# Will this change to a Trainium2 kernel pass its check?

The kernel runs 3 model parts in a row (whispd, granmoe, helium) on the 8 cores of one Trainium2 chip. It is written with Tile and Bass and kept as a source tree under src/, which a build step joins into one file. The check builds it, runs it in the instruction-level simulator with the race detector on, and compares the outputs with a reference. The source before the change passes.

## The change

~~~diff
--- a/src/granmoe/loads.py
+++ b/src/granmoe/loads.py
@@ -19,5 +19,6 @@
         rows, step = k.ins["granmoe_w_down"][e].rearrange("(p c) n -> p c n", c=4), 1 if (e, "wd") in TRICKLE else 4
         for c in range(0, 4, step):
             out.append(Load(f"wd{e}.{c}", getattr(k.t, f"wd{e}")[:, c : c + step, :], rows[:, c : c + step, :], (), step == 1))
-    return out
+    early = next(i for i, load in enumerate(out) if load.name.startswith("wg2"))
+    return out[:early], out[early:]
 
--- a/src/helium/attend.py
+++ b/src/helium/attend.py
@@ -8,24 +8,24 @@
 from src.helium.qkv import sparse
 def scores(k):
     t = k.t
-    wait(k, k.pe, ("hel.dve", 4), ("hel.act", 5))
+    wait(k, k.pe, ("hel.dve", 5), ("hel.act", 5))
     out = k.ps[2][0:PAIRS, 0:KEYS]
     chain(k.pe, out, [(t.q_sparse[:, PAIRS * b : PAIRS * b + PAIRS], t.keys_t[:, b, 0:KEYS]) for b in range(B)], opens=True).then_inc(k.sem("hel.pe"), 1)
 def soft(k):
     t, d, out = k.t, k.sem("hel.dve"), k.ps[2][0:PAIRS, 0:KEYS]
     wait(k, k.dve, ("hel.pe", 7))
     softmax.negated_max(k.dve, t.hel_max[:], out).then_inc(d, 1)
-    wait(k, k.act, ("hel.dve", 5))
+    wait(k, k.act, ("hel.dve", 6))
     k.act.activation(out=t.weights[:], in_=out, func=FN.Exp, bias=t.hel_max[:, 0:1], accum_out=t.hel_sum[:]).then_inc(k.sem("hel.act"), 1)
     wait(k, k.dve, ("hel.act", 6))
     k.dve.reciprocal(out=t.hel_sum[:], in_=t.hel_sum[:]).then_inc(d, 1)
-    k.dve.wait_ge(d, 6)
+    k.dve.wait_ge(d, 7)
     k.dve.tensor_scalar(out=t.shares[:], in0=t.weights[:], scalar1=t.hel_sum[:, 0:1], scalar2=None, op0=MUL).then_inc(d, 1)
-    k.dve.wait_ge(d, 7)
+    k.dve.wait_ge(d, 8)
     k.dve.tensor_scalar(out=t.newest[:], in0=t.batch[:], scalar1=t.weights[:, E : E + 1], scalar2=t.hel_sum[:, 0:1], op0=MUL, op1=MUL).then_inc(d, 1)
 def turned(k):
     t = k.t
-    wait(k, k.pe, ("hel.dve", 8), ("hel.act", 3))
+    wait(k, k.pe, ("hel.dve", 9), ("hel.act", 3))
     turn(k.pe, [(k.pb[3][:, 0:PAIRS], t.shares[:, 0:E]), (k.pb[3][0:B, PAIRS : 2 * PAIRS], t.newest[:])], t.ident).then_inc(k.sem("hel.pe"), 1)
     wait(k, k.dve, ("hel.pe", 8))
     k.dve.tensor_copy(out=sparse(t.p_sparse), in_=k.pb[3][:, 0:PAIRS].rearrange("s (g b) -> s b g", g=2)[:, 0:B, :]).then_inc(k.sem("hel.dve"), 1)
@@ -33,17 +33,17 @@
 def mix(k, index):
     t = k.t
     need(k, k.pe, index, "v_cache")
-    wait(k, k.pe, ("hel.dve", 10))
+    wait(k, k.pe, ("hel.dve", 11))
     out = k.ps[4][0:PAIRS, 0:E]
     pairs = [(t.p_sparse[:, PAIRS * b : PAIRS * b + PAIRS], t.v_cache[:, b, :]) for b in range(B)]
     chain(k.pe, out, pairs + [(t.newest_t[:], t.qkv[:, 3 * E : 4 * E])], opens=True).then_inc(k.sem("hel.pe"), 1)
     wait(k, k.dve, ("hel.pe", 9))
     for g in range(2):
         k.dve.tensor_copy(out=t.mix_h[:, E * g : E * g + E], in_=out[32 * g : 32 * g + B, :]).then_inc(k.sem("hel.dve"), 1)
-    wait(k, k.pe, ("hel.dve", 12))
+    wait(k, k.pe, ("hel.dve", 13))
     turn(k.pe, [(k.pb[5][0:16, B * j : B * j + B], t.mix_h[:, j:256:16]) for j in range(16)], t.ident).then_inc(k.sem("hel.pe"), 1)
     wait(k, k.dve, ("hel.pe", 10))
     k.dve.tensor_copy(out=t.mix_ht[:], in_=k.pb[5][0:16, 0 : 16 * B]).then_inc(k.sem("hel.dve"), 1)
-    wait(k, k.pool, ("hel.dve", 13))
+    wait(k, k.pool, ("hel.dve", 14))
     exchange.gather(k, "mix_h", t.mix_hall[:].rearrange("p j b -> p (j b)"), t.mix_ht[:], "R e c -> S (R e) c")
 
--- a/src/helium/cache.py
+++ b/src/helium/cache.py
@@ -26,7 +26,7 @@
         dve.scalar_tensor_tensor(out=t.turn_all[:, out], in0=t.ident[:, src], scalar=t.turn_by[:, 2:3], in1=t.turned_cos[:, out], op0=MUL, op1=ADD).then_inc(d, 1)
 def keys(k, n, index):
     t, bank = k.t, k.pb[5 + n]
-    need(k, k.pe, index, "k_cache")
+    need(k, k.pe, index, f"k_cache.{n}")
     turn(k.pe, [(bank[:, E * i : E * i + E], t.k_cache[:, GROUP * n + i, :]) for i in range(GROUP)], t.ident).then_inc(k.sem("cache.turned"), 1)
     engine = k.act if n == 1 else k.dve
     wait(k, engine, ("cache.turned", n + 1), ("mlp.down", 2))
--- a/src/helium/fold.py
+++ /dev/null
@@ -1,18 +0,0 @@
-from src.common.kinds import ADD, FN, MUL
-from src.common.order import wait
-from src.common.stream import need
-from src.helium.config import CHUNKS
-def chunk(k, c, index):
-    t = k.t
-    if c == 0:
-        for h in (0, 1):
-            for n in ("q", "k", "v"):
-                for engine in (k.act, k.dve):
-                    need(k, engine, index, f"w{n}_h.{h}")
-        wait(k, k.act, ("rot.dve", 1))
-    wait(k, k.act, ("fold.dve", max(c - 1, 0)))
-    second = t.second[:, c % 2, :]
-    k.act.activation(out=second, in_=t.wqkv[:, CHUNKS + c, :], func=FN.Copy, scale=t.hel_gain[:, CHUNKS + c : CHUNKS + c + 1]).then_inc(k.sem("fold.act"), 1)
-    wait(k, k.dve, ("fold.act", c + 1), ("rot.dve", 1))
-    k.dve.scalar_tensor_tensor(out=t.wqkv[:, c, :], in0=t.wqkv[:, c, :], scalar=t.hel_gain[:, c : c + 1], in1=second, op0=MUL, op1=ADD).then_inc(k.sem("fold.dve"), 1)
-
--- a/src/helium/loads.py
+++ b/src/helium/loads.py
@@ -1,5 +1,6 @@
 from src.common.stream import Load
-READ = (("moe.turned", 2),)
+READ_OUT = (("heads.pe", 2), ("cq.pe", 1))
+READ_OUT2 = (("heads2.pe", 2),)
 def vectors(k):
     t = k.t
     rows = [(t.hel_gain_in[:].rearrange("p (h c) -> p h c", h=2), k.ins["helium_g_a"].rearrange("(h p c) -> p h c", h=2, c=8))]
@@ -7,17 +8,16 @@
         src = k.ins["helium_" + name].rearrange("o i -> i o")
         rows += [(out[odd:128:2, :], src) for odd in (0, 1)]
     return rows
+def cached_keys(k):
+    src = k.ins["helium_k_past"].rearrange("b o s e -> s (b o) e")
+    return [Load(f"k_cache.{n}", k.t.k_cache[:, 8 * n : 8 * n + 8, :], src[:, 8 * n : 8 * n + 8, :], READ_OUT + READ_OUT2, True) for n in range(3)]
 def weights(k):
-    t = k.t
-    wqkv = t.wqkv[:].rearrange("p (h c) n -> p h c n", h=2)
-    proj = lambda name: k.ins["helium_w_" + name].rearrange("(h p c) n -> p h c n", h=2, c=8)
-    cache = lambda name: k.ins[f"helium_{name}_past"].rearrange("b o s e -> s (b o) e")
-    out = []
-    for name, lo, hi in (("q", 0, 256), ("k", 256, 384), ("v", 384, 512)):
-        for h in range(2):
-            out.append(Load(f"w{name}_h.{h}", wqkv[:, h, :, lo:hi], proj(name)[:, h], READ))
-    out.append(Load("k_cache", t.k_cache[:], cache("k"), READ))
-    out.append(Load("v_cache", t.v_cache[:], cache("v"), READ))
-    out.append(Load("woh", t.woh[:], k.ins["helium_w_o"].rearrange("(p j) n -> p j n", j=16), READ))
+    t, out = k.t, []
+    for name in ("q", "k", "v"):
+        src = k.ins["helium_w_" + name].rearrange("(h p c) n -> p h c n", h=2, c=8)
+        dst = getattr(t, f"w{name}_h")[:].rearrange("p (h c) n -> p h c n", h=2)
+        out.append(Load(f"w{name}_h", dst, src, READ_OUT))
+    out.append(Load("v_cache", t.v_cache[:], k.ins["helium_v_past"].rearrange("b o s e -> s (b o) e"), READ_OUT2))
+    out.append(Load("woh", t.woh[:], k.ins["helium_w_o"].rearrange("(p j) n -> p j n", j=16), READ_OUT))
     return out
 
--- a/src/helium/output.py
+++ b/src/helium/output.py
@@ -6,7 +6,7 @@
 from src.helium.config import B
 def residual(k):
     t = k.t
-    wait(k, k.pe, ("hel.dve", 4))
+    wait(k, k.pe, ("hel.dve", 5))
     chain(k.pe, k.ps[6][0:B, 0:256], [(t.ident[0:B, 0:B], t.x2[:, ds(k.at.pe_column, 256)])], opens=True)
 def emit(k, index):
     t = k.t
@@ -15,6 +15,6 @@
     chain(k.pe, k.ps[6][0:B, 0:256], [(t.mix_hall[:, j, :], t.woh[:, j, :]) for j in range(16)]).then_inc(k.sem("hel.pe"), 1)
     wait(k, k.dve, ("hel.pe", 11))
     k.dve.tensor_copy(out=t.y_own[:], in_=k.ps[6][0:B, 0:256]).then_inc(k.sem("hel.dve"), 1)
-    wait(k, k.pool, ("hel.dve", 14))
+    wait(k, k.pool, ("hel.dve", 15))
     exchange.to_root(k, "y2", lambda rank: (t.y2[:, rank, :], t.y_own[:]))
 
--- a/src/helium/plan.py
+++ b/src/helium/plan.py
@@ -3,7 +3,9 @@
 from src.granmoe import plan as before
 from src.whispd import plan as whispd
 STREAM, _ = lay("stream", 0, [
-    ("wqkv", [128, 16, 512], BF16),
+    ("wq_h", [128, 16, 256], BF16),
+    ("wk_h", [128, 16, 128], BF16),
+    ("wv_h", [128, 16, 128], BF16),
     ("woh", [128, 16, 256], BF16),
     ("k_cache", [128, 24, 128], BF16),
     ("v_cache", [128, 24, 128], BF16),
@@ -28,7 +30,7 @@
     ("turn_all", [128, 128], BF16),
 ])
 LOW, LOW_END = lay("state", before.LOW_END, [
-    ("h_h", [128, 8, 24], BF16),
+    ("h_h", [128, 16, 24], BF16),
     ("squares", [128, 192], BF16),
     ("hel_rstd", [24, 1], F32),
     ("qkv", [24, 512], BF16),
@@ -40,7 +42,6 @@
     ("newest", [64, 24], BF16),
     ("newest_t", [24, 64], BF16),
 ])
-FAR, _ = lay("state", whispd.STATE_END, [("second", [128, 2, 512], BF16)])
 assert LOW_END <= whispd.AT["keys_c"]
-PLACES = STREAM + CONSTS + LOW + FAR
+PLACES = STREAM + CONSTS + LOW
 
--- a/src/helium/qkv.py
+++ b/src/helium/qkv.py
@@ -1,14 +1,19 @@
 from src.common.kinds import FN, MUL
 from src.common.matmul import chain
 from src.common.order import wait
+from src.common.stream import need
 from src.common.transpose import turn
 from src.helium import tokens
 from src.helium.config import B, CHUNKS, E, SCALE, STEP
-def project(k):
+def project(k, index):
     t, pe = k.t, k.pe
-    wait(k, pe, ("hel.dve", 1), ("fold.dve", CHUNKS))
-    for c in range(CHUNKS):
-        last = pe.matmul(k.ps[4][0:B, :], lhsT=t.h_h[:, c, :], rhs=t.wqkv[:, c, :], start=c == 0, stop=c == CHUNKS - 1, skip_group_check=True)
+    parts = ((t.wq_h, 0, 256), (t.wk_h, 256, 384), (t.wv_h, 384, 512))
+    for s in range(2 * CHUNKS):
+        wait(k, pe, ("hel.dve", s // CHUNKS + 1))
+        for n, (w, lo, hi) in enumerate(parts):
+            if s == 0:
+                need(k, pe, index, ("wq_h", "wk_h", "wv_h")[n])
+            last = pe.matmul(k.ps[4][0:B, lo:hi], lhsT=t.h_h[:, s, :], rhs=w[:, s, :], start=s == 0 and n == 0, stop=s == 2 * CHUNKS - 1, skip_group_check=True)
     last.then_inc(k.sem("hel.pe"), 1)
     tokens.factor(k)
     wait(k, k.dve, ("hel.pe", 2), ("hel.act", 3))
@@ -17,11 +22,11 @@
     return tensor[:].rearrange("p (b x) -> p b x", x=STEP)[:, :, 0:33:32]
 def rotate(k):
     t, pe = k.t, k.pe
-    wait(k, pe, ("hel.dve", 2), ("cache.copied_dve", 2), ("cache.copied", 1))
+    wait(k, pe, ("hel.dve", 3), ("cache.copied_dve", 2), ("cache.copied", 1))
     turn(pe, [(k.pb[5][:, B * i : B * i + B], t.qkv[:, E * i : E * i + E]) for i in range(3)], t.ident).then_inc(k.sem("hel.pe"), 1)
     wait(k, k.dve, ("hel.pe", 4))
     k.dve.tensor_copy(out=t.qk_t[:], in_=k.pb[5][:, 0 : 3 * B]).then_inc(k.sem("hel.dve"), 1)
-    wait(k, pe, ("hel.dve", 3), ("rot.dve", 8))
+    wait(k, pe, ("hel.dve", 4), ("rot.dve", 8))
     chain(pe, k.ps[6][:, 0:B], [(t.turn_all[:], t.qk_t[:, 0:B])], opens=True).then_inc(k.sem("hel.pe"), 1)
     chain(pe, k.ps[7][:, 0 : 2 * B], [(t.turn_all[:], t.qk_t[:, B : 3 * B])], opens=True).then_inc(k.sem("hel.pe"), 1)
     wait(k, k.dve, ("hel.pe", 5), ("cache.zero", 2))
--- a/src/helium/tokens.py
+++ b/src/helium/tokens.py
@@ -1,5 +1,5 @@
 from src.common import exchange
-from src.common.kinds import FN
+from src.common.kinds import FN, MUL
 from src.common.matmul import chain
 from src.common.order import wait
 from src.common.transpose import turn
@@ -9,8 +9,13 @@
     exchange.landed(k, k.pe, "x2")
     turn(k.pe, [(k.pb[2][:, B * c : B * c + B], t.x2[:, c:1024:CHUNKS]) for c in range(CHUNKS)], t.ident).then_inc(k.sem("hel.pe"), 1)
     wait(k, k.dve, ("hel.pe", 1))
-    k.dve.tensor_copy(out=t.h_h[:], in_=k.pb[2][:, 0 : CHUNKS * B].rearrange("p (c b) -> p c b", c=CHUNKS)).then_inc(k.sem("hel.dve"), 1)
-    wait(k, k.act, ("hel.dve", 1))
+    x = k.pb[2][:, 0 : CHUNKS * B].rearrange("p (c b) -> p c b", c=CHUNKS)
+    wait(k, k.dve, ("rot.dve", 1))
+    for h in range(2):
+        some = slice(CHUNKS * h, CHUNKS * h + CHUNKS)
+        gain = t.hel_gain[:, some].rearrange("p (c o) -> p c o", o=1).broadcast_to([128, CHUNKS, B])
+        k.dve.tensor_tensor(out=t.h_h[:, some, :], in0=x, in1=gain, op=MUL).then_inc(k.sem("hel.dve"), 1)
+    wait(k, k.act, ("hel.dve", 2))
     k.act.activation(out=t.squares[:], in_=k.pb[2][:, 0 : CHUNKS * B], func=FN.Square).then_inc(k.sem("hel.act"), 1)
 def factor(k):
     t = k.t
--- a/src/schedule.py
+++ b/src/schedule.py
@@ -3,13 +3,14 @@
 from src.granmoe import combine, experts
 from src.granmoe import loads as granmoe_loads
 from src.granmoe import tokens as granmoe_tokens
-from src.helium import attend, cache, fold, output
+from src.helium import attend, cache, output
 from src.helium import loads as helium_loads
 from src.helium import qkv as helium_qkv
 from src.helium import tokens as helium_tokens
 from src.whispd import biases, cross_attn, cross_kv, cross_q, handover, loads, mlp, norms, out_proj, qkv, self_attn
 def emit(k):
-    every = loads.weights(k) + granmoe_loads.weights(k) + helium_loads.weights(k)
+    early, late = granmoe_loads.weights(k)
+    every = loads.weights(k) + early + helium_loads.cached_keys(k) + late + helium_loads.weights(k)
     index = {load.name: i for i, load in enumerate(every)}
     enter(k, every)
     whispd(k, index)
@@ -88,7 +89,9 @@
     cache.rotation(k)
     cache.zeros(k)
     exchange.blank_elsewhere(k, k.t.y0_rest, k.t.y1, k.t.y2)
-    warm.spin(k, 60, bank=4)
+    for n in range(3):
+        cache.keys(k, n, index)
+    warm.spin(k, 16, bank=4)
     granmoe_tokens.turned(k)
     granmoe_tokens.factor(k)
     tables.silu(k)
@@ -97,19 +100,13 @@
     combine.part(k)
 def helium(k, index):
     tables.logs(k)
-    warm.spin(k, 20, bank=3)
+    warm.spin(k, 36, bank=3)
     combine.scatter_helium(k)
-    for n in range(3):
-        cache.keys(k, n, index)
-    for c in range(4):
-        fold.chunk(k, c, index)
     combine.gather_helium(k)
-    for c in range(4, 8):
-        fold.chunk(k, c, index)
-    warm.spin(k, 20, bank=4)
+    warm.spin(k, 36, bank=4)
     helium_tokens.emit(k)
     combine.scattered(k)
-    helium_qkv.project(k)
+    helium_qkv.project(k, index)
     helium_qkv.rotate(k)
     attend.scores(k)
     attend.soft(k)
--- a/src/whispd/loads.py
+++ b/src/whispd/loads.py
@@ -21,7 +21,7 @@
     w, src, n = getattr(k.t, dst), k.ins["whispd_" + name].rearrange("(p c) n -> p c n", c=6), 6 // pieces
     return [Load(f"{dst}.{i}", w[:, n * i : n * i + n, :], src[:, n * i : n * i + n, :], after if i == 0 else (), trickle) for i in range(pieces)]
 def weights(k):
-    mem = k.ins["whispd_mem"].rearrange("(i p) d -> p i d", p=128)
+    mem = k.ins["whispd_mem"].rearrange("(p i) d -> p i d", p=128)
     down = k.ins["whispd_w_down"].rearrange("(m p) n -> p m n", p=128)
     mem = [Load(f"mem.{a}", k.t.mem[:, a:b, :], mem[:, a:b, :]) for a, b in ((0, 1), (1, 3), (3, 6))]
     heads = (("heads", 32), ("heads.left", 32))
~~~

## Review

The diff moves the helium key loads ahead of the late granmoe loads, drops fold, splits wqkv into three tiles, and moves cache.keys into an earlier phase. Question from the diff's hunk in src/schedule.py: what stands before and after the moved cache.keys on the engines, and which calls use banks 2 to 7 around it?

~~~text
$ cat -n src/schedule.py | sed -n '1,80p'
1	from src.common import consts, exchange, stream, tables, vectors, warm
2	from src.common.order import wait
3	from src.granmoe import combine, experts
4	from src.granmoe import loads as granmoe_loads
5	from src.granmoe import tokens as granmoe_tokens
6	from src.helium import attend, cache, fold, output
7	from src.helium import loads as helium_loads
8	from src.helium import qkv as helium_qkv
9	from src.helium import tokens as helium_tokens
10	from src.whispd import biases, cross_attn, cross_kv, cross_q, handover, loads, mlp, norms, out_proj, qkv, self_attn
11	def emit(k):
12	    every = loads.weights(k) + granmoe_loads.weights(k) + helium_loads.weights(k)
13	    index = {load.name: i for i, load in enumerate(every)}
14	    enter(k, every)
15	    whispd(k, index)
16	    granmoe(k, index)
17	    helium(k, index)
18	    settle(k)
19	def enter(k, every):
20	    vectors.fetch(k, k.sp, "kv", loads.group(k, "kv"))
21	    stream.issue(k, every)
22	    tables.logs(k)
23	    k.locate()
24	    consts.emit(k)
25	    exchange.meet(k)
26	    for name in ("gain", "qkv", "cross", "mlp"):
27	        vectors.fetch(k, k.pool, name, loads.group(k, name))
28	    vectors.fetch(k, k.pool, "granmoe", granmoe_loads.vectors(k))
29	    vectors.fetch(k, k.pool, "helium", helium_loads.vectors(k))
30	def whispd(k, index):
31	    t = k.t
32	    k.pe.wait_ge(k.sem("consts.pool"), 1)
33	    warm.spin(k, 40)
34	    wait(k, k.pe, ("vec.kv", 32), ("consts.dve", 2))
35	    norms.statistics(k, index)
36	    biases.emit(k, 0)
37	    norms.normalize(k)
38	    cross_kv.turned(k, 0, index)
39	    cross_kv.lifted(k, 0)
40	    for i in range(cross_kv.OWN):
41	        if i + 1 < cross_kv.OWN:
42	            cross_kv.turned(k, i + 1, index)
43	            cross_kv.lifted(k, i + 1)
44	        cross_kv.products(k, i, index)
45	        cross_kv.copies(k, i)
46	        if i == 2:
47	            norms.turn_in(k)
48	        if i == 4:
49	            wait(k, k.pe, ("vec.qkv", 48), ("ln_a.hi", 3))
50	            qkv.seed(k)
51	            biases.emit(k, 1)
52	        if i in (3, 5):
53	            cross_kv.piece(k, i // 4)
54	    qkv.emit(k, index)
55	    self_attn.scores(k)
56	    warm.spin(k, 6)
57	    self_attn.maxima(k)
58	    self_attn.shift(k)
59	    warm.spin(k, 8)
60	    self_attn.mix(k)
61	    warm.spin(k, 8)
62	    self_attn.turned(k)
63	    out_proj.gather(k, "heads", t.mix_t, t.mix_all, ("self.dve", 5))
64	    out_proj.seed_x(k, index)
65	    norms.other_gains(k)
66	    cross_q.seed(k)
67	    warm.spin(k, 24)
68	    out_proj.project(k, "heads", index, "wo", 2, t.mix_all)
69	    norms.before_cross(k, meanwhile=lambda: warm.spin(k, 30))
70	    cross_q.emit(k, index)
71	    out_proj.seed_bias(k)
72	    cross_attn.emit(k)
73	    cross_attn.finish(k)
74	    out_proj.gather(k, "heads2", t.mix_t2, t.mix_all2, ("cross.mix_t", 1))
75	    mlp.seed(k)
76	    warm.spin(k, 30, bank=3)
77	    consts.emit_folds(k)
78	    out_proj.project(k, "heads2", index, "wco", 6, t.mix_all2)
79	    norms.before_mlp(k, meanwhile=lambda: warm.spin(k, 30, bank=3))
80	    tables.gelu(k)
~~~

Lines 1-80 end before the moved call, so they did not show its neighbours; they show granmoe after whispd and one stream.issue over the whole list at line 21. Question, following the diff's hunk at line 88: what stands on the engines around the new place of cache.keys, through the experts and to the end of helium?

~~~text
$ cat -n src/schedule.py | sed -n '80,135p'
80	    tables.gelu(k)
81	    mlp.up(k, index)
82	    mlp.quarter(k)
83	    tables.logs(k)
84	    mlp.down(k, index)
85	    handover.emit(k)
86	def granmoe(k, index):
87	    granmoe_tokens.gain(k)
88	    cache.rotation(k)
89	    cache.zeros(k)
90	    exchange.blank_elsewhere(k, k.t.y0_rest, k.t.y1, k.t.y2)
91	    warm.spin(k, 60, bank=4)
92	    granmoe_tokens.turned(k)
93	    granmoe_tokens.factor(k)
94	    tables.silu(k)
95	    granmoe_tokens.eighth(k)
96	    experts.emit(k, index)
97	    combine.part(k)
98	def helium(k, index):
99	    tables.logs(k)
100	    warm.spin(k, 20, bank=3)
101	    combine.scatter_helium(k)
102	    for n in range(3):
103	        cache.keys(k, n, index)
104	    for c in range(4):
105	        fold.chunk(k, c, index)
106	    combine.gather_helium(k)
107	    for c in range(4, 8):
108	        fold.chunk(k, c, index)
109	    warm.spin(k, 20, bank=4)
110	    helium_tokens.emit(k)
111	    combine.scattered(k)
112	    helium_qkv.project(k)
113	    helium_qkv.rotate(k)
114	    attend.scores(k)
115	    attend.soft(k)
116	    combine.output(k)
117	    warm.spin(k, 16, bank=4)
118	    attend.turned(k)
119	    attend.mix(k, index)
120	    output.residual(k)
121	    warm.spin(k, 30, bank=7)
122	    output.emit(k, index)
123	def settle(k):
124	    exchange.landed(k, k.pool, "meet")
125	    sent = {"meet": 16, "heads": 32, "kv.in0": 16, "kv.in1": 16, "heads2": 32, "slices": 32, "x2_in": 16, "x2": 16, "y1_in": 16, "mix_h": 16, "y1": 8}
126	    exchange.left(k, k.pool, *sent.items())
127	    exchange.left_by_some(k, "y0", 64, handover.READERS)
128	    exchange.left_by_some(k, "y0_rest", 8, handover.OTHERS)
129	    exchange.at_root(k, ("y0_rest", 24), ("y1", 64))
130	    exchange.left(k, k.pool, ("y2", 8))
131	    exchange.at_root(k, ("y2", 64))
~~~

The diff's hunk, set into lines 86-98, puts cache.keys between blank_elsewhere and granmoe_tokens.turned, ahead of experts.emit. Following the diff's bank expression in src/helium/cache.py: which banks do granmoe and helium code open, and could banks 5, 6 and 7 of the key transposes meet another user between transpose and copy?

~~~text
$ grep -rnE '(k\.p[sb]\[|bank)' src
src/main.py:15:    slab, banks = arena.slab(nc)
src/main.py:16:    with slab, banks as psum:
src/schedule.py:76:    warm.spin(k, 30, bank=3)
src/schedule.py:79:    norms.before_mlp(k, meanwhile=lambda: warm.spin(k, 30, bank=3))
src/schedule.py:91:    warm.spin(k, 60, bank=4)
src/schedule.py:100:    warm.spin(k, 20, bank=3)
src/schedule.py:109:    warm.spin(k, 20, bank=4)
src/schedule.py:117:    warm.spin(k, 16, bank=4)
src/schedule.py:121:    warm.spin(k, 30, bank=7)
src/common/warm.py:1:def spin(k, count, bank=7):
src/common/warm.py:3:        k.pe.matmul(k.ps[bank][:, 0:128], lhsT=k.t.ident[:], rhs=k.t.ident[:], start=True, stop=True, skip_group_check=True)
src/common/warm.py:4:def spin_beside(k, count, bank, first):
src/common/warm.py:6:        k.pe.matmul(k.ps[bank][0:96, first : first + 128], lhsT=k.t.ident[:, 0:96], rhs=k.t.ident[:], start=False, stop=True, skip_group_check=True)
src/common/arena.py:26:def banks(psum):
src/common/arena.py:34:        nc.psum_tensor("banks", [128, 8 * 512], F32),
src/common/context.py:9:        self.ps, self.pb = arena.banks(psum)
src/common/prenorm.py:27:def normalize_banks(k, name, tile):
src/common/prenorm.py:35:def transposed(k, name, m, gain, bias, bank, out, ready_at):
src/common/prenorm.py:40:            dst = k.pb[bank + part]
src/common/prenorm.py:46:        src = k.pb[bank][:, c * rows : (c + 1) * rows]
src/common/prenorm.py:50:        src = k.pb[bank + 1][:, (c - 3) * rows : (c - 2) * rows]
src/common/prenorm.py:52:def residual(k, name, tile, gain, bias, bank, out, meanwhile):
src/common/prenorm.py:54:    normalize_banks(k, name, tile)
src/common/prenorm.py:56:    transposed(k, name, 1, gain, bias, bank, out, [[(name + ".dve", 5), (name + ".act", 3)]])
src/whispd/cross_attn.py:13:    bank = k.ps[2 + r % RING]
src/whispd/cross_attn.py:21:    chain(k.pe, bank[0:ROWS, :].rearrange("q (i r) -> q i r", i=4), [(t.queries_c[0:E, h, :], t.keys_c[0:E, 4 * j : 4 * j + 4, h, :])], opens=True).then_inc(k.sem("cross.s"), 1)
src/whispd/cross_attn.py:23:    softmax.negated_max(k.dve, t.neg9[:, r : r + 1], bank[0:ROWS, :]).then_inc(k.sem("cross.max"), 1)
src/whispd/cross_attn.py:30:    src = k.ps[4][E : E + 1, h * 96 : h * 96 + 96]
src/whispd/cross_attn.py:34:    k.act.copy(out=k.t.queries_c[E : E + 1, h, :], in_=k.ps[4][E : E + 1, h * 96 : h * 96 + 96]).then_inc(k.sem("cross.row"), 1)
src/whispd/cross_attn.py:37:    bank = k.ps[SHIFTED[u % 2]]
src/whispd/cross_attn.py:41:        last = k.pe.matmul(bank[:, i * 96 : i * 96 + 96], lhsT=t.keys_c[:, 4 * j + i, h, :], rhs=t.queries_c[:, h, :], start=i == 0, stop=True, skip_group_check=True)
src/whispd/cross_attn.py:45:    softmax.weights(k.act, out, bank[:, 0:384].rearrange("r (i q) -> r i q", i=4), SCALE).then_inc(k.sem("cross.exp"), 1)
src/whispd/cross_attn.py:51:        last = chain(k.pe, k.ps[6][0:ROWS, h * WIDE : h * WIDE + WIDE], [(t.probs_c[:, h, i, :], t.values_c[:, i, h, :])], opens=h == 0 and i == 0)
src/whispd/cross_attn.py:82:    mixed = k.ps[6][0:ROWS, 0 : HEADS * WIDE].rearrange("q (h e) -> q h e", h=HEADS)
src/whispd/cross_attn.py:85:    turn(k.pe, [(k.pb[2][0:32, j * 96 : j * 96 + 96], t.mixed[:, j:192:6]) for j in range(6)], t.ident).then_inc(k.sem("cross.turned"), 1)
src/whispd/cross_attn.py:87:    k.dve.tensor_copy(out=t.mix_t2[:], in_=k.pb[2][0:32, 0:576]).then_inc(k.sem("cross.mix_t"), 1)
src/whispd/cross_q.py:9:    for i, (out, cols) in enumerate(pair_and_third(k.ps[4], 96)):
src/whispd/cross_q.py:12:    t, ps = k.t, k.ps[4]
src/whispd/cross_kv.py:16:    turn(k.pe, [(k.pb[7][:, c * 128 : c * 128 + 128], t.mem[:, i, c:768:6]) for c in range(6)], t.ident).then_inc(k.sem("kv.turned"), 1)
src/whispd/cross_kv.py:20:    k.act.copy(out=t.mem_t[:, i % 2], in_=k.pb[7][:, 0:768].rearrange("p (c r) -> p c r", c=6)).then_inc(k.sem("kv.mem_t"), 1)
(133 lines in all)
~~~

The schedule gives the order but not the load queue behaviour. Following stream.issue at src/schedule.py line 21 and Load and need in the diff: how does src/common/stream.py queue the loads, what do the after and trickle fields mean, and can one load block those behind it?

~~~text
$ cat -n src/common/stream.py | sed -n '1,60p'
1	RING, TRICKLE = 8, 3
2	class Load:
3	    def __init__(self, name, dst, src, after=(), trickle=False):
4	        self.name, self.dst, self.src, self.after, self.trickle = name, dst, src, after, trickle
5	def slot(k, i):
6	    return k.sem(f"stream.{i % RING}")
7	def complete(k, engine, i):
8	    engine.wait_ge(slot(k, i), 16 * (i // RING + 1))
9	def issue(k, loads):
10	    for i, load in enumerate(loads):
11	        for name, count in load.after:
12	            k.sp.wait_ge(k.sem(name), count)
13	        ahead = i - (TRICKLE if load.trickle else RING)
14	        if ahead >= 0:
15	            complete(k, k.sp, ahead)
16	        if load.trickle and i >= RING:
17	            complete(k, k.sp, i - RING)
18	        k.sp.dma_start(out=load.dst, in_=load.src).then_inc(slot(k, i), 16)
19	def need(k, engine, index, name):
20	    complete(k, engine, index[name])
~~~

In src/common/stream.py lines 9-18 one SP queue issues loads in order and a load's after-waits hold back those behind it. The bank list was cut before granmoe and helium, so bank sharing stays unanswered. Hazards: stream bytes, early loads' waits, banks, semaphore counts. Question, from src/helium/plan.py in the diff: where does each plan.py place its tiles?

~~~text
$ grep -rnE '(lay\(|^    \("[a-z_0-9]+", \[.*(STREAM|stream)|PLACES|END|AT\[|def lay|\("w[a-z_0-9]*", \[)' src
src/main.py:17:        k = Context(tc, ins, psum, shared.PLACES + whispd_plan.PLACES + granmoe_plan.PLACES + helium_plan.PLACES)
src/common/arena.py:5:FIRST, END = 16512, 229344
src/common/arena.py:11:assert FIRST + _at <= END, FIRST + _at
src/common/arena.py:12:def lay(region, start, rows):
src/common/arena.py:33:        nc.sbuf_tensor("slab", [128, END - FIRST], mybir.dt.uint8),
src/common/plan.py:3:PLACES, END = lay("consts", 0, [
src/whispd/plan.py:4:STREAM, _ = lay("stream", 0, [
src/whispd/plan.py:5:    ("wq", [128, 6, 192], BF16),
src/whispd/plan.py:6:    ("wk", [128, 6, 192], BF16),
src/whispd/plan.py:7:    ("wv", [128, 6, 192], BF16),
src/whispd/plan.py:9:    ("wck", [128, 6, 192], BF16),
src/whispd/plan.py:10:    ("wcv", [128, 6, 192], BF16),
src/whispd/plan.py:11:    ("wo", [128, 6, 768], BF16),
src/whispd/plan.py:12:    ("wcq", [128, 6, 192], BF16),
src/whispd/plan.py:13:    ("wco", [128, 6, 768], BF16),
src/whispd/plan.py:14:    ("wup", [128, 6, 768], BF16),
src/whispd/plan.py:15:    ("wdown", [128, 6, 768], BF16),
src/whispd/plan.py:17:CONSTS, CONSTS_END = lay("consts", shared.END, [
src/whispd/plan.py:24:STATE, STATE_END = lay("state", 0, [
src/whispd/plan.py:52:OVER_X, _ = lay("state", AT["x"], [("probs_c", [128, 3, 12, 96], BF16)])
src/whispd/plan.py:53:OVER_PROBS, _ = lay("state", AT["x"], [("quarter_x", [96, 768], F32)])
src/whispd/plan.py:54:OVER_KEYS, _ = lay("state", AT["keys_c"], [
src/whispd/plan.py:58:OWN, OVER_END = lay("state", AT["keys_c"] + 7680, [("own", [24, 768], BF16)])
src/whispd/plan.py:60:assert OVER_END <= AT["values_c"]
src/whispd/plan.py:61:OVER_MEM, _ = lay("state", AT["mem_t"] + 1536, [("y0_rest", [64, 768], BF16)])
src/whispd/plan.py:62:PLACES = STREAM + CONSTS + STATE + OWN + OVER_MEM + OVER_X + OVER_PROBS + OVER_KEYS
src/granmoe/plan.py:4:EXPERTS, _ = lay("experts", 0, [(f"{n}{e}", [128, 4, 1024] if n == "wd" else [128, 8, 512], BF16) for e in range(4) for n in ("wg", "wu", "wd")])
src/granmoe/plan.py:5:CONSTS, CONSTS_END = lay("consts", before.CONSTS_END, [
src/granmoe/plan.py:14:LOW, LOW_END = lay("state", 0, [
src/granmoe/plan.py:21:assert LOW_END <= before.AT["keys_c"]
src/granmoe/plan.py:22:HIGH, HIGH_END = lay("state", before.AT["keys_c"], [
src/granmoe/plan.py:27:assert HIGH_END <= before.AT["keys_c"] + 7680
src/granmoe/plan.py:28:FAR, FAR_END = lay("state", before.AT["values_c"], [
src/granmoe/plan.py:33:assert FAR_END <= before.AT["mem_t"] + 1536
src/granmoe/plan.py:34:PLACES = EXPERTS + CONSTS + LOW + HIGH + FAR
src/helium/plan.py:5:STREAM, _ = lay("stream", 0, [
src/helium/plan.py:6:    ("wqkv", [128, 16, 512], BF16),
src/helium/plan.py:7:    ("woh", [128, 16, 256], BF16),
src/helium/plan.py:21:CONSTS, _ = lay("consts", before.CONSTS_END, [
src/helium/plan.py:30:LOW, LOW_END = lay("state", before.LOW_END, [
(44 lines in all)
~~~

src/common/stream.py lines 9-18 show that the load queue is one SP order. Following the first diff hunk: which names, destinations and after-waits do the granmoe weight loads carry, and do loads ahead of the key loads wait on semaphores that fire only after cache.keys on the PE?

~~~text
$ cat -n src/granmoe/loads.py | sed -n '1,25p'
1	from src.common.stream import Load
2	from src.granmoe.config import BLOCKS, EXPERTS
3	def vectors(k):
4	    gain = k.ins["granmoe_g_m"]
5	    rows = [(k.t.moe_gain_in[:, s : s + n], gain[f : f + 128 * n].rearrange("(p c) -> p c", c=n)) for s, f, n in BLOCKS]
6	    return rows + [(k.t.gates[:], k.ins["granmoe_gates"][:, :])]
7	GATES = {(1, "wu"): [("heads2", 32), ("heads2.left", 32)], (2, "wg"): [("y0", 48)]}
8	TRICKLE = ((1, "wg"),)
9	def weights(k):
10	    out = []
11	    for e in range(EXPERTS):
12	        for short, name in (("wg", "gate"), ("wu", "up")):
13	            src, dst, trickle = k.ins["granmoe_w_" + name], getattr(k.t, f"{short}{e}"), (e, short) in TRICKLE
14	            for s, f, n in BLOCKS:
15	                rows, step = src[e, f : f + 128 * n, :].rearrange("(p c) n -> p c n", c=n), 2 if trickle else n
16	                for c in range(0, n, step):
17	                    after = GATES.get((e, short), ()) if s + c == 0 else ()
18	                    out.append(Load(f"{short}{e}.{s + c}", dst[:, s + c : s + c + step, :], rows[:, c : c + step, :], after, trickle))
19	        rows, step = k.ins["granmoe_w_down"][e].rearrange("(p c) n -> p c n", c=4), 1 if (e, "wd") in TRICKLE else 4
20	        for c in range(0, 4, step):
21	            out.append(Load(f"wd{e}.{c}", getattr(k.t, f"wd{e}")[:, c : c + step, :], rows[:, c : c + step, :], (), step == 1))
22	    return out
~~~

src/granmoe/loads.py line 7 gates wg2 on y0 48, so the key loads stand ahead of that gate, behind wu1's heads2 gates; plan tile sizes under stream remain open. Following src/schedule.py line 96 and the bank hazard: which PSUM banks does experts.emit open, and does it wait on the key copies?

~~~text
$ cat -n src/granmoe/experts.py | sed -n '1,70p'
1	from src.common import exchange
2	from src.common.kinds import FN, MUL
3	from src.common.matmul import chain
4	from src.common.order import wait
5	from src.common.stream import need
6	from src.common.transpose import turn
7	from src.granmoe import tokens
8	from src.granmoe.config import EXPERTS
9	from src.granmoe.loads import TRICKLE
10	def block(e, matrix, slot):
11	    return slot // 2 * 2 if (e, matrix) in TRICKLE else (0, 0, 2, 2, 2, 2, 6, 6)[slot]
12	def products(k, e, slots, index):
13	    t, ring, order = k.t, e % 2, tokens.ORDER
14	    seen = {(w, block(e, w, slot)) for w in ("wg", "wu") for slot in order[: order.index(slots[0])]}
15	    for slot in slots:
16	        if e == 0:
17	            tokens.ready(k, k.pe, slot)
18	        for w, bank, done, used in (("wg", 4, "moe.g", "moe.silu"), ("wu", 6, "moe.u", "moe.hid")):
19	            if slot == order[0] and e >= 2:
20	                wait(k, k.pe, (used, e - 1))
21	            if (w, block(e, w, slot)) not in seen:
22	                need(k, k.pe, index, f"{w}{e}.{block(e, w, slot)}")
23	                seen.add((w, block(e, w, slot)))
24	            last = k.pe.matmul(k.ps[bank + ring][:, :], lhsT=t.h_m[:, slot, :], rhs=getattr(t, f"{w}{e}")[:, slot, :], start=slot == order[0], stop=slot == order[-1], skip_group_check=True)
25	            if slot == order[-1]:
26	                last.then_inc(k.sem(done), 1)
27	def hidden(k, e):
28	    t, ring = k.t, e % 2
29	    wait(k, k.act, ("moe.g", e + 1), ("moe.hid", max(e - 1, 0)), ("moe.rs", 2))
30	    k.act.activation(out=t.silu[:, ring, :], in_=k.ps[4 + ring][:, :], func=FN.Silu, scale=t.moe_rstd[:, 0:1]).then_inc(k.sem("moe.silu"), 1)
31	    wait(k, k.dve, ("moe.u", e + 1), ("moe.silu", e + 1), ("moe.t", max(e - 1, 0)), ("moe.gated", 1))
32	    k.dve.scalar_tensor_tensor(out=t.hidden[:, ring, :], in0=k.ps[6 + ring][:, :], scalar=t.gated[:, e : e + 1], in1=t.silu[:, ring, :], op0=MUL, op1=MUL).then_inc(k.sem("moe.hid"), 1)
33	def turned(k, e):
34	    t, ring = k.t, e % 2
35	    wait(k, k.pe, ("moe.hid", e + 1), ("moe.hid_t", max(e - 1, 0)))
36	    turn(k.pe, [(k.pb[2 + ring][:, 128 * c : 128 * c + 128], t.hidden[:, ring, c:512:4]) for c in range(4)], t.ident).then_inc(k.sem("moe.t"), 1)
37	    wait(k, k.dve, ("moe.t", e + 1))
38	    if e == 0:
39	        exchange.left(k, k.dve, ("slices", 32), ("heads", 32), ("heads2", 32))
40	    k.dve.tensor_copy(out=t.hidden_t[:, ring], in_=k.pb[2 + ring][:, 0:512].rearrange("f (c t) -> f c t", c=4)).then_inc(k.sem("moe.hid_t"), 1)
41	def down(k, e, index):
42	    t = k.t
43	    for c in range(4) if (e, "wd") in TRICKLE else (0,):
44	        need(k, k.pe, index, f"wd{e}.{c}")
45	    wait(k, k.pe, ("moe.hid_t", e + 1))
46	    for n in (0, 1):
47	        last = chain(k.pe, k.ps[n][:, :], [(t.hidden_t[:, e % 2, c, :], getattr(t, f"wd{e}")[:, c, 512 * n : 512 * n + 512]) for c in range(4)], opens=e == 0)
48	        if e == EXPERTS - 1:
49	            last.then_inc(k.sem("moe.y"), 1)
50	def emit(k, index):
51	    order = tokens.ORDER
52	    products(k, 0, order, index)
53	    hidden(k, 0)
54	    for e in range(1, EXPERTS):
55	        products(k, e, order[:5], index)
56	        turned(k, e - 1)
57	        products(k, e, order[5:], index)
58	        hidden(k, e)
59	        down(k, e - 1, index)
60	    turned(k, EXPERTS - 1)
61	    down(k, EXPERTS - 1, index)
~~~

The granmoe loads showed the order, not the key transposes. Following the diff hunk at line 26 of src/helium/cache.py: which banks, engines, semaphores and tiles do keys, rotation and zeros use, and what does the copy of each bank signal?

~~~text
$ cat -n src/helium/cache.py | sed -n '1,45p'
1	from src.common.kinds import ADD, FREE, MUL
2	from src.common.order import wait
3	from src.common.stream import need
4	from src.common.transpose import turn
5	from src.helium.config import E
6	GROUP = 8
7	def zeros(k):
8	    wait(k, k.pool, ("mlp.down", 2))
9	    for i, tensor in enumerate((k.t.q_sparse, k.t.p_sparse)):
10	        wait(k, k.pool, ("cache.zero", i))
11	        k.pool.memset(tensor[:], 0.0).then_inc(k.sem("cache.zero"), 1)
12	def rotation(k):
13	    t, dve, d = k.t, k.dve, k.sem("rot.dve")
14	    even, odd = slice(0, 127, 2), slice(1, 128, 2)
15	    wait(k, dve, ("vec.helium", 80))
16	    dve.tensor_copy(out=t.hel_gain[:], in_=t.hel_gain_in[:]).then_inc(d, 1)
17	    dve.tensor_reduce(out=t.turn_by[:, 0:1], in_=t.ident[:, even], axis=FREE, op=ADD).then_inc(d, 1)
18	    dve.tensor_copy(out=t.turn_by[:, 3:4], in_=t.cos_in[:]).then_inc(d, 1)
19	    dve.wait_ge(d, 3)
20	    dve.tensor_scalar(out=t.turn_by[:, 1:2], in0=t.turn_by[:, 0:1], scalar1=2.0, scalar2=-1.0, op0=MUL, op1=ADD).then_inc(d, 1)
21	    dve.wait_ge(d, 4)
22	    dve.tensor_tensor(out=t.turn_by[:, 2:3], in0=t.turn_by[:, 1:2], in1=t.sin_in[:], op=MUL).then_inc(d, 1)
23	    dve.tensor_scalar(out=t.turned_cos[:], in0=t.ident[:], scalar1=t.turn_by[:, 3:4], scalar2=None, op0=MUL).then_inc(d, 1)
24	    dve.wait_ge(d, 6)
25	    for out, src in ((even, odd), (odd, even)):
26	        dve.scalar_tensor_tensor(out=t.turn_all[:, out], in0=t.ident[:, src], scalar=t.turn_by[:, 2:3], in1=t.turned_cos[:, out], op0=MUL, op1=ADD).then_inc(d, 1)
27	def keys(k, n, index):
28	    t, bank = k.t, k.pb[5 + n]
29	    need(k, k.pe, index, "k_cache")
30	    turn(k.pe, [(bank[:, E * i : E * i + E], t.k_cache[:, GROUP * n + i, :]) for i in range(GROUP)], t.ident).then_inc(k.sem("cache.turned"), 1)
31	    engine = k.act if n == 1 else k.dve
32	    wait(k, engine, ("cache.turned", n + 1), ("mlp.down", 2))
33	    copy = engine.copy if n == 1 else engine.tensor_copy
34	    copy(out=t.keys_t[:, GROUP * n : GROUP * n + GROUP, 0:E], in_=bank[:, :].rearrange("e (b s) -> e b s", b=GROUP)).then_inc(k.sem("cache.copied" if n == 1 else "cache.copied_dve"), 1)
~~~

src/granmoe/experts.py lines 12-26 show expert 0 opening banks 4 and 6 and expert 1 banks 5 and 7, with tokens.ready as the guard in expert 0; src/helium/cache.py lines 28-34 put ACT on bank 6, DVE on 5 and 7. Following tokens.ready: which engine writes each h_m slot, and does the first slot's wait follow ACT's bank 6 copy?

~~~text
$ cat -n src/granmoe/tokens.py | sed -n '1,70p'
1	from src.common import exchange
2	from src.common.kinds import ADD, FN, MUL
3	from src.common.order import wait
4	from src.common.transpose import turn
5	from src.granmoe.config import CHUNKS, D, EPS
6	LO, HI = (0, 6, 1, 7, 2), (3, 4, 5)
7	ORDER = (0, 3, 6, 1, 4, 7, 5, 2)
8	def ready(k, engine, slot):
9	    name, done = ("moe.lo", LO) if slot in LO else ("moe.hi", HI)
10	    wait(k, engine, (name, done.index(slot) + 1))
11	def gain(k):
12	    wait(k, k.dve, ("vec.granmoe", 64))
13	    k.dve.tensor_copy(out=k.t.moe_gain[:], in_=k.t.moe_gain_in[:]).then_inc(k.sem("moe.gain"), 1)
14	def turned(k):
15	    t = k.t
16	    exchange.landed(k, k.pe, "y0", 48)
17	    wait(k, k.pe, ("hand.act", 1), ("hand.dve", 1))
18	    for part in (0, 1):
19	        blocks = []
20	        for i, (_, first, step) in enumerate(CHUNKS[3 * part : 3 * part + 3]):
21	            blocks.append((k.pb[2 + part][:, 128 * i : 128 * i + 128], t.y0[:, first : first + 127 * step + 1 : step]))
22	        turn(k.pe, blocks, t.ident).then_inc(k.sem("moe.turned"), 1)
23	    wait(k, k.dve, ("moe.turned", 1), ("moe.gain", 1))
24	    for slot in LO:
25	        src = k.pb[2][:, 128 * (slot % 6) : 128 * (slot % 6) + 128]
26	        k.dve.tensor_scalar(out=t.h_m[:, slot, :], in0=src, scalar1=t.moe_gain[:, slot : slot + 1], scalar2=None, op0=MUL).then_inc(k.sem("moe.lo"), 1)
27	    wait(k, k.act, ("moe.turned", 2), ("moe.gain", 1))
28	    for slot in HI:
29	        src = k.pb[3][:, 128 * (slot - 3) : 128 * (slot - 3) + 128]
30	        k.act.activation(out=t.h_m[:, slot, :], in_=src, func=FN.Copy, scale=t.moe_gain[:, slot : slot + 1]).then_inc(k.sem("moe.hi"), 1)
31	def factor(k):
32	    t = k.t
33	    k.act.activation(out=t.scratch[:], in_=t.y0[:], func=FN.Square, accum_out=t.moe_squares[:, 0:1]).then_inc(k.sem("moe.sq"), 1)
34	    twice = t.y0[:, 0:256]
35	    k.dve.scalar_tensor_tensor(out=t.hidden[:, 0, 0:256], in0=twice, scalar=1.0, in1=twice, op0=MUL, op1=MUL, accum_out=t.moe_squares[:, 1:2]).then_inc(k.sem("moe.st"), 1)
36	    wait(k, k.dve, ("moe.sq", 1), ("moe.st", 1))
37	    k.dve.tensor_tensor(out=t.moe_sum[:], in0=t.moe_squares[:, 0:1], in1=t.moe_squares[:, 1:2], op=ADD).then_inc(k.sem("moe.st"), 1)
38	    wait(k, k.act, ("moe.st", 2))
39	    k.act.activation(out=t.moe_rstd[:], in_=t.moe_sum[:], func=FN.Ln, scale=1.0 / D, bias=EPS).then_inc(k.sem("moe.rs"), 1)
40	    wait(k, k.act, ("moe.rs", 1))
41	    k.act.activation(out=t.moe_rstd[:], in_=t.moe_rstd[:], func=FN.Exp, scale=-0.5).then_inc(k.sem("moe.rs"), 1)
42	    wait(k, k.dve, ("moe.rs", 2))
43	    k.dve.tensor_scalar(out=t.gated[:], in0=t.gates[:], scalar1=t.moe_rstd[:, 0:1], scalar2=None, op0=MUL).then_inc(k.sem("moe.gated"), 1)
44	def eighth(k):
45	    t = k.t
46	    exchange.landed(k, k.pool, "y0", 48)
47	    for i, (lo, n) in enumerate(((0, 768), (768, 256))):
48	        wait(k, k.pool, ("moe.eighth", i))
49	        k.pool.tensor_scalar(out=t.eighth[:, lo : lo + n], in0=t.y0[:, 0:n], scalar1=0.125, scalar2=None, op0=MUL).then_inc(k.sem("moe.eighth"), 1)
~~~

src/granmoe/tokens.py lines 6-10 and 23-30 show slot 0 first, made by DVE, with ACT's moe.hi not needed until slot 3; so bank 6 has no guard seen against ACT's copy. Following src/common/arena.py line 26 from the bank list: do pb[6] and ps[6] name the same PSUM bytes, and how does lay place stream and experts?

~~~text
$ cat -n src/common/arena.py | sed -n '1,40p'
1	import math
2	from types import SimpleNamespace
3	from concourse import mybir
4	from src.common.kinds import BF16, F32, width
5	FIRST, END = 16512, 229344
6	REGIONS = {}
7	_at = 0
8	for _name, _size in (("stream", 61440), ("experts", 98304), ("consts", 12800), ("state", 40288)):
9	    REGIONS[_name] = (_at, _size)
10	    _at += _size
11	assert FIRST + _at <= END, FIRST + _at
12	def lay(region, start, rows):
13	    out, at = [], start
14	    for name, shape, dtype in rows:
15	        size = math.prod(shape[1:]) * width(dtype)
16	        out.append((name, shape, dtype, region, at))
17	        at += -(-size // 32) * 32
18	    assert at <= REGIONS[region][1], (region, start, at)
19	    return out, at
20	def place(nc, placings):
21	    t = SimpleNamespace()
22	    for name, shape, dtype, region, at in placings:
23	        tensor = nc.alloc_sbuf_tensor_at(name, list(shape), dtype, offset=FIRST + REGIONS[region][0] + at)
24	        setattr(t, name, tensor)
25	    return t
26	def banks(psum):
27	    wide = psum[:, :].bitcast(BF16)
28	    f32 = [psum[:, 512 * b : 512 * (b + 1)] for b in range(8)]
29	    b16 = [wide[:, 1024 * b : 1024 * (b + 1)] for b in range(8)]
30	    return f32, b16
31	def slab(nc):
32	    return (
33	        nc.sbuf_tensor("slab", [128, END - FIRST], mybir.dt.uint8),
34	        nc.psum_tensor("banks", [128, 8 * 512], F32),
35	    )
~~~

Both sides of bank 6 are read except the waits before it. Following hand.act and hand.dve at src/granmoe/tokens.py line 17, from handover.emit at src/schedule.py line 85: which instructions raise these counts, do they precede the key copies on ACT, and which banks does handover read?

~~~text
$ cat -n src/whispd/handover.py | sed -n '1,50p'
1	from src.common import exchange, warm
2	from src.common.matmul import chain
3	from src.common.order import wait
4	from src.whispd.out_proj import HALVES
5	OWN, READ = 24, 128
6	READERS = (0, 1, 2, 3, 4, 5)
7	OTHERS = (5, 6, 7)
8	def _rows(rank, lo, hi):
9	    first = OWN * rank
10	    return max(first, lo), min(first + OWN, hi)
11	def _cut(k, dst, lo, hi):
12	    def of_rank(rank):
13	        a, b = _rows(rank, lo, hi)
14	        return (dst[a - lo : b - lo], k.t.own[a - OWN * rank : b - OWN * rank]) if a < b else None
15	    return of_rank
16	def emit(k):
17	    t = k.t
18	    wait(k, k.pool, ("mlp.part", 2))
19	    exchange.within_half(k, "slices", lambda g, member: (t.slices[OWN * g : OWN * g + OWN], t.part[OWN * member : OWN * member + OWN]))
20	    warm.spin(k, 24, bank=4)
21	    exchange.landed(k, k.pe, "slices", 32)
22	    wait(k, k.pe, ("consts.dve", 7))
23	    for bank, lo, hi in HALVES:
24	        chain(k.pe, k.ps[2 + bank][0:OWN, 0 : hi - lo], [(t.fold24[:], t.slices[:, lo:hi])], opens=True).then_inc(k.sem("hand.pe"), 1)
25	    wait(k, k.act, ("hand.pe", 1))
26	    k.act.copy(out=t.own[:, 0:512], in_=k.ps[2][0:OWN, :]).then_inc(k.sem("hand.act"), 1)
27	    wait(k, k.dve, ("hand.pe", 2))
28	    k.dve.tensor_copy(out=t.own[:, 512:768], in_=k.ps[3][0:OWN, 0:256]).then_inc(k.sem("hand.dve"), 1)
29	    wait(k, k.pool, ("hand.act", 1), ("hand.dve", 1))
30	    exchange.to_all(k, "y0", _cut(k, t.y0, 0, READ))
31	    exchange.to_root(k, "y0_rest", _cut(k, t.y0_rest, READ, 192))
~~~

src/common/arena.py lines 26-30 show pb[6] and ps[6] on the same bytes; src/whispd/handover.py lines 25-28 raise hand.act and hand.dve before the key copies. Following exchange.landed on PE at src/granmoe/tokens.py line 16: does this wait for y0 order ACT's bank 6 copy before PE?

~~~text
$ cat -n src/common/exchange.py | sed -n '1,80p'
1	from src.common import routes
2	LANDED = 16
3	ROOT = 0
4	def meet(k):
5	    k.pool.remote_sem_update_broadcast(k.sem("meet"), k.sem("meet.left"), replica_group_size=8)
6	def gather(k, name, out, src, pattern, **sizes):
7	    return k.pool.remote_dma_broadcast_einops(out, src, k.sem(name), k.sem(name + ".left"), repeat=pattern, sizes=sizes or None)
8	def scatter(k, name, out, src, pattern, **sizes):
9	    return k.pool.remote_dma_broadcast_einops(out, src, k.sem(name), k.sem(name + ".left"), rearrange=pattern, sizes=sizes or None)
10	def within_half(k, name, out_src):
11	    for arm, rank in routes.arms(k):
12	        for member in range(4):
13	            routes.send(k, arm, rank // 4 * 4 + member, routes.NEAR, *out_src(rank % 4, member), name)
14	def across_halves(k, name, moves):
15	    for arm, rank in routes.arms(k):
16	        for out, src in moves:
17	            routes.send(k, arm, rank ^ 4, routes.FAR, out, src, name)
18	def to_all(k, name, out_src_of_rank):
19	    for arm, rank in routes.arms(k):
20	        if move := out_src_of_rank(rank):
21	            for to in sorted(range(8), key=lambda to: to // 4 == rank // 4):
22	                routes.send(k, arm, to, routes.halves(rank, to), *move, name)
23	def to_root(k, name, out_src_of_rank):
24	    for arm, rank in routes.arms(k):
25	        if move := out_src_of_rank(rank):
26	            routes.send(k, arm, ROOT, routes.halves(rank, ROOT), *move, name)
27	def landed(k, engine, name, count=LANDED):
28	    engine.wait_ge(k.sem(name), count)
29	def left(k, engine, *sends):
30	    for name, count in sends:
31	        engine.wait_ge(k.sem(name + ".left"), count)
32	def at_root(k, *arrivals):
33	    for _, rank in routes.arms(k):
34	        if rank == ROOT:
35	            for name, count in arrivals:
36	                landed(k, k.pool, name, count)
37	def left_by_some(k, name, count, ranks):
38	    for _, rank in routes.arms(k):
39	        if rank in ranks:
40	            left(k, k.pool, (name, count))
41	def blank_elsewhere(k, *tensors):
42	    for _, rank in routes.arms(k):
43	        for i, tensor in enumerate(tensors if rank != ROOT else ()):
44	            k.pool.wait_ge(k.sem("blank"), i)
45	            k.pool.memset(tensor[:], 0.0).then_inc(k.sem("blank"), 1)
46	            k.pool.wait_ge(k.sem("blank"), i + 1)
~~~

src/common/exchange.py lines 27-28 show landed as a wait on the engine handed to it, here PE, for y0's count; the y0 sends wait for hand.act and hand.dve (src/whispd/handover.py lines 29-30), not for the key copy. Bank 6 stays unguarded on the lines read: ACT copies it, PE reopens it after DVE's moe.lo 1. Stream placement, READ_OUT counts and state tiles stay open. Question: does the check report a data race?

## Verdict

1. The change moves cache.keys from after experts.emit to ahead of granmoe_tokens.turned (src/schedule.py lines 91-103).
2. cache.py lines 28-34: PE transposes into banks 5, 6, 7; ACT copies bank 6 (n=1), DVE copies banks 5 and 7. arena.py lines 26-30: pb[6] and ps[6] are the same bytes.
3. experts.py lines 18-24: expert 0 opens banks 4 and 6, expert 1 opens 5 and 7. For e below 2 no wait names cache.copied; for e=0 tokens.ready is the guard.
4. Banks 5 and 7: DVE's copies precede its moe.lo increments (tokens.py line 26), and PE waits for those. Closed.
5. Bank 6: ORDER starts with slot 0, in LO, so PE waits for moe.lo 1 from DVE. ACT's moe.hi is first needed at slot 3, after the slot 0 matmul wrote bank 6. hand.act 1 is raised before the copy (handover.py line 26), and PE's wait for y0 (tokens.py line 16) does not cover the copy. ACT's read is unordered with PE's write. This fires.
6. Load queue: wg2's y0 gate (granmoe/loads.py line 7) now stands behind the key loads; wu1's heads2 gates stand ahead, and come from whispd. A deadlock is unlikely, though the heads.pe, cq.pe and heads2.pe counts were not read.
7. Open: those counts against stream bytes, shifted LOW tiles, the mem permutation, mlp's use of banks 5 to 7. Bank 6 weighs most: data race.

Forecast: data race.

## The check

~~~text
tile_stack_whispd_granmoe_helium.py: 45 modules, 1500 lines
E   concourse.bass_interp.WorkerRaceCondition: Worker process crashed during simulation: 5 (exit code 1), 6 (exit code 1), 7 (exit code 1), 8 (exit code 1)
E   Worker 5 raised bass_rust.PsumBankConflict: PSUM bank conflict (core 4): PE WRITE(banks) and the earlier Activation READ(banks) both use PSUM bank 6, partitions 0-31, and nothing orders them: the earlier instruction is Activation instruction #50 and engine PE is only synchronized with Activation instructions through #49. Two engines may not access one 2048-byte PSUM bank within the same 32-partition quadrant at the same time, reads included and whether or not their bytes overlap (here partitions 0-127 on Activation and 0-127 on PE): the bank is one single-ported RAM per partition and the hardware does not arbitrate. On trn2 the NEFF runs to completion and NRT reports TRAINIUM_NC_ERROR_TYPE_PSUM_COLLISION (NRT_EXEC_COMPLETED_WITH_ERR, code 1004), a colliding read can return corrupted data and a colliding Activation or DVE write is mostly dropped; measured for every pairing of a PE write, an Activation read or write and a DVE read or write in one block, clean across quadrants and across banks. Order the two with a semaphore wait, or put them on different banks. (neuron-cc's schedul
E   Prior Instruction I-21111 : ACT TensorCopy wait:S[mlp.down]>=2 out=[dt.bfloat16@timed_kernel/keys_t_187_set+1040:[[3120, 128], [130, 8], [1, 128]]] in=[dt.bfloat16@banks_set+6144:[[8192, 128], [1, 1024]]]  update:S[cache.copied]++1 layer=timed_kernel
E   Current Instruction I-21182 :  PE Matmult wait:S[stream.5]>=64 out=[dt.float32@banks_set+3072:[[4096, 128], [1, 512]]] in=[dt.bfloat16@timed_kernel/wu0_152_set:[[4096, 128], [1, 512]], dt.bfloat16@timed_kernel/h_m_170_set:[[1024, 128], [1, 128]]] start_tensor_calc=True stop_tensor_calc=False tile_size=(128, 128) tile_position=(0, 0)  layer=timed_kernel
E   Prior READ AP: PhysicalAccessPattern(ap=[[8192, 128], [1, 1024]], offset=6144, dtype=dt.bfloat16, dynamic_ap_info=None, memref='banks', memsetref='banks_set', shape_register=None, bass_ap=None)
E   Current WRITE AP: PhysicalAccessPattern(ap=[[4096, 128], [1, 512]], offset=3072, dtype=dt.float32, dynamic_ap_info=None, memref='banks', memsetref='banks_set', shape_register=None, bass_ap=None)
E   Prior Instruction Traceback:
E     File "test_sim_stack_whispd_granmoe_helium.py", line 1161, in test_tile_stack_whispd_granmoe_helium
E       _rtest()
E     File "test_sim_stack_whispd_granmoe_helium.py", line 867, in test_tile_stack_whispd_granmoe_helium
E       _ret = tile_stack_whispd_granmoe_helium_kernel(tc, ins, outs)
E     File "src/main.py:19, in tile_stack_whispd_granmoe_helium_kernel
E       schedule__emit(k)
E     File "src/schedule.py:17, in schedule__emit
E       schedule__granmoe(k, index)
E     File "src/schedule.py:93, in schedule__granmoe
E       helium_cache__keys(k, n, index)
E     File "src/helium/cache.py:34, in helium_cache__keys
E       copy(out=t.keys_t[:, helium_cache__GROUP * n : helium_cache__GROUP * n + helium_cache__GROUP, 0:helium_config__E], in_=bank[:, :].rearrange("e (b s) -> e b s", b=helium_cache__GROUP)).then_inc(k.sem("cache.copied" if n == 1 else "cache.copied_dve"), 1)
E   Current Instruction Traceback:
E     File "test_sim_stack_whispd_granmoe_helium.py", line 1161, in test_tile_stack_whispd_granmoe_helium
E       _rtest()
E     File "test_sim_stack_whispd_granmoe_helium.py", line 867, in test_tile_stack_whispd_granmoe_helium
E       _ret = tile_stack_whispd_granmoe_helium_kernel(tc, ins, outs)
E     File "src/main.py:19, in tile_stack_whispd_granmoe_helium_kernel
E       schedule__emit(k)
E     File "src/schedule.py:17, in schedule__emit
E       schedule__granmoe(k, index)
E     File "src/schedule.py:99, in schedule__granmoe
E       granmoe_experts__emit(k, index)
E     File "src/granmoe/experts.py:52, in granmoe_experts__emit
E       granmoe_experts__products(k, 0, order, index)
E     File "src/granmoe/experts.py:24, in granmoe_experts__products
E       last = k.pe.matmul(k.ps[bank + ring][:, :], lhsT=t.h_m[:, slot, :], rhs=getattr(t, f"{w}{e}")[:, slot, :], start=slot == order[0], stop=slot == order[-1], skip_group_check=True)
E   (The other workers' errors are in this exception's `raised`, and on stderr.)
1 failed
~~~

## Finding the cause

The check reported the race: bank 6, ACT's key copy at src/helium/cache.py line 34 against PE's matmul at src/granmoe/experts.py line 24. Following its remark that other workers' errors are on stderr: do the errors recorded in check.log name other banks, engines or tiles?

~~~text
$ grep -rnE '(raised |RaceCondition|BankConflict|Conflict:|conflict \(core|uninitialized|Sem\[)' check.log
245:E   concourse.bass_interp.WorkerRaceCondition: Worker process crashed during simulation: 5 (exit code 1), 6 (exit code 1), 7 (exit code 1), 8 (exit code 1)
246:E   Worker 5 raised bass_rust.PsumBankConflict: PSUM bank conflict (core 4): PE WRITE(banks) and the earlier Activation READ(banks) both use PSUM bank 6, partitions 0-31, and nothing orders them: the earlier instruction is Activation instruction #50 and engine PE is only synchronized with Activation instructions th
~~~

The printed failure covers bank 6 between ACT and PE. Following the cache.copied names in that message: where over the whole of src/ are cache.copied, cache.copied_dve and cache.turned raised or waited on, so that a new PE wait can be counted against each increment?

~~~text
$ grep -rnE 'cache\.(copied|turned)' src
src/helium/cache.py:30:    turn(k.pe, [(bank[:, E * i : E * i + E], t.k_cache[:, GROUP * n + i, :]) for i in range(GROUP)], t.ident).then_inc(k.sem("cache.turned"), 1)
src/helium/cache.py:32:    wait(k, engine, ("cache.turned", n + 1), ("mlp.down", 2))
src/helium/cache.py:34:    copy(out=t.keys_t[:, GROUP * n : GROUP * n + GROUP, 0:E], in_=bank[:, :].rearrange("e (b s) -> e b s", b=GROUP)).then_inc(k.sem("cache.copied" if n == 1 else "cache.copied_dve"), 1)
src/helium/qkv.py:25:    wait(k, pe, ("hel.dve", 3), ("cache.copied_dve", 2), ("cache.copied", 1))
~~~

The stream placement and the ground under the shifted LOW tiles were left open. Following src/whispd/plan.py from the earlier list of lay calls: what is the tile at line 8, and do the offsets of wo, wcq and wco leave the key loads covered by READ_OUT and READ_OUT2?

~~~text
$ cat -n src/whispd/plan.py | sed -n '1,62p'
1	from src.common import plan as shared
2	from src.common.arena import lay
3	from src.common.kinds import BF16, F32
4	STREAM, _ = lay("stream", 0, [
5	    ("wq", [128, 6, 192], BF16),
6	    ("wk", [128, 6, 192], BF16),
7	    ("wv", [128, 6, 192], BF16),
8	    ("mem", [128, 6, 768], BF16),
9	    ("wck", [128, 6, 192], BF16),
10	    ("wcv", [128, 6, 192], BF16),
11	    ("wo", [128, 6, 768], BF16),
12	    ("wcq", [128, 6, 192], BF16),
13	    ("wco", [128, 6, 768], BF16),
14	    ("wup", [128, 6, 768], BF16),
15	    ("wdown", [128, 6, 768], BF16),
16	])
17	CONSTS, CONSTS_END = lay("consts", shared.END, [
18	    ("rows", [1, 4224], BF16),
19	    ("gains_in", [128, 36], BF16),
20	    ("gains", [128, 36], F32),
21	    ("k_bias", [128, 2, 3], F32),
22	    ("v_bias", [128, 2, 192], BF16),
23	])
24	STATE, STATE_END = lay("state", 0, [
25	    ("x", [96, 2, 768], BF16),
26	    ("xn", [96, 2, 768], BF16),
27	    ("h_t", [128, 6, 192], BF16),
28	    ("ln_stats", [96, 2, 2, 6], F32),
29	    ("ln_mean", [96, 2, 2], F32),
30	    ("ln_rstd", [96, 2], F32),
31	    ("ln_shift", [96, 1], F32),
32	    ("neg", [96, 3], BF16),
33	    ("neg9", [96, 9], F32),
34	    ("inverse", [96, 3], F32),
35	    ("queries", [65, 3, 96], BF16),
36	    ("keys", [65, 3, 192], BF16),
37	    ("values", [96, 2, 3, 65], BF16),
38	    ("probs", [96, 2, 288], BF16),
39	    ("mixed", [96, 192], BF16),
40	    ("mix_t", [32, 576], BF16),
41	    ("mix_all", [128, 6, 96], BF16),
42	    ("queries_c", [65, 3, 96], BF16),
43	    ("keys_c", [65, 12, 3, 128], BF16),
44	    ("values_c", [128, 12, 3, 65], BF16),
45	    ("mem_t", [128, 2, 6, 128], BF16),
46	    ("mix_t2", [32, 576], BF16),
47	    ("mix_all2", [128, 6, 96], BF16),
48	    ("slices", [96, 768], BF16),
49	    ("y0", [128, 768], BF16),
50	])
51	AT = {name: at for name, _, _, _, at in STATE}
52	OVER_X, _ = lay("state", AT["x"], [("probs_c", [128, 3, 12, 96], BF16)])
53	OVER_PROBS, _ = lay("state", AT["x"], [("quarter_x", [96, 768], F32)])
54	OVER_KEYS, _ = lay("state", AT["keys_c"], [
55	    ("hid_t", [128, 6, 96], BF16),
56	    ("part", [96, 768], BF16),
57	])
58	OWN, OVER_END = lay("state", AT["keys_c"] + 7680, [("own", [24, 768], BF16)])
59	AT |= {name: at for name, _, _, _, at in OVER_KEYS}
60	assert OVER_END <= AT["values_c"]
61	OVER_MEM, _ = lay("state", AT["mem_t"] + 1536, [("y0_rest", [64, 768], BF16)])
62	PLACES = STREAM + CONSTS + STATE + OWN + OVER_MEM + OVER_X + OVER_PROBS + OVER_KEYS
~~~

Bank use ahead of the moved transposes was left open: src/helium/cache.py line 32 waits for mlp.down 2, which names the mlp. Following that semaphore to src/whispd/mlp.py: which banks does the mlp use, and could 5, 6 or 7 still be read when PE transposes the keys?

~~~text
$ cat -n src/whispd/mlp.py | sed -n '1,60p'
1	from src.common import exchange
2	from src.common.kinds import ADD, FN
3	from src.common.matmul import chain, row
4	from src.common.order import wait
5	from src.common.prenorm import ORDER, ready
6	from src.common.stream import need
7	from src.whispd.config import B_DOWN, B_UP, ROWS
8	from src.whispd.out_proj import HALVES
9	def seed(k):
10	    t = k.t
11	    for m in range(6):
12	        row(k.pe, _hidden(k, m), t.rows[0:1, B_UP + 128 * m : B_UP + 128 * m + 128], t.ones[0:1, 0:96], opens=m % 3 == 0)
13	    for bank, lo, hi in HALVES:
14	        row(k.pe, k.ps[6 + bank][0:ROWS, 0 : hi - lo], t.quarter[0:1, 0:96], t.rows[0:1, B_DOWN + lo : B_DOWN + hi], opens=True)
15	def _hidden(k, m):
16	    return k.ps[4 + m // 3][:, m % 3 * 96 : m % 3 * 96 + 96]
17	def up(k, index):
18	    t = k.t
19	    for i in (3, 4, 5):
20	        need(k, k.pe, index, f"wup.{i}")
21	    for m in range(6):
22	        for c in ORDER:
23	            if m == 0:
24	                ready(k, k.pe, "ln_m", c)
25	            last = chain(k.pe, _hidden(k, m), [(t.wup[:, c, 128 * m : 128 * m + 128], t.h_t[:, c, 0:96])])
26	        if m % 3 == 2:
27	            last.then_inc(k.sem("mlp.up"), 1)
28	    exchange.left(k, k.act, ("kv.in0", 16), ("kv.in1", 16))
29	    for i in range(2):
30	        wait(k, k.act, ("mlp.up", i + 1))
31	        k.act.activation(out=t.hid_t[:, 3 * i : 3 * i + 3, :], in_=k.ps[4 + i][:, 0:288].rearrange("f (m q) -> f m q", m=3), func=FN.Gelu_apprx_tanh).then_inc(k.sem("mlp.act"), 1)
32	def quarter(k):
33	    wait(k, k.act, ("ln_m.dve", 5), ("ln_m.act", 3))
34	    for bank, lo, hi in HALVES:
35	        k.act.mul(k.t.quarter_x[:, lo:hi], k.ps[bank][0:ROWS, 0 : hi - lo], 0.25).then_inc(k.sem("mlp.quarter"), 1)
36	def down(k, index):
37	    t = k.t
38	    for i in range(2):
39	        need(k, k.pe, index, f"wdown.{i}")
40	    for bank, lo, hi in HALVES:
41	        for m in range(6):
42	            wait(k, k.pe, ("mlp.act", m // 3 + 1))
43	            last = chain(k.pe, k.ps[6 + bank][0:ROWS, 0 : hi - lo], [(t.hid_t[:, m, :], t.wdown[:, m, lo:hi])])
44	        last.then_inc(k.sem("mlp.down"), 1)
45	    for bank, lo, hi in HALVES:
46	        wait(k, k.dve, ("mlp.down", bank + 1), ("mlp.quarter", bank + 1))
47	        k.dve.tensor_tensor(out=t.part[:, lo:hi], in0=k.ps[6 + bank][0:ROWS, 0 : hi - lo], in1=t.quarter_x[:, lo:hi], op=ADD).then_inc(k.sem("mlp.part"), 1)
~~~

The helium state order is known only from the diff's hunks. Following src/helium/plan.py there: which LOW tiles stand after h_h, and where does keys_t lie, now that it is written ahead of the experts?

~~~text
$ cat -n src/helium/plan.py | sed -n '1,48p'
1	from src.common.arena import lay
2	from src.common.kinds import BF16, F32
3	from src.granmoe import plan as before
4	from src.whispd import plan as whispd
5	STREAM, _ = lay("stream", 0, [
6	    ("wq_h", [128, 16, 256], BF16),
7	    ("wk_h", [128, 16, 128], BF16),
8	    ("wv_h", [128, 16, 128], BF16),
9	    ("woh", [128, 16, 256], BF16),
10	    ("k_cache", [128, 24, 128], BF16),
11	    ("v_cache", [128, 24, 128], BF16),
12	    ("keys_t", [128, 24, 130], BF16),
13	    ("q_sparse", [128, 1560], BF16),
14	    ("p_sparse", [128, 1560], BF16),
15	    ("x2_in", [24, 1024], BF16),
16	    ("x2", [24, 1024], BF16),
17	    ("mix_h", [24, 256], BF16),
18	    ("mix_ht", [16, 384], BF16),
19	    ("mix_hall", [128, 16, 24], BF16),
20	    ("y_own", [24, 256], BF16),
21	    ("y2", [24, 8, 256], BF16),
22	])
23	CONSTS, _ = lay("consts", before.CONSTS_END, [
24	    ("hel_gain_in", [128, 16], BF16),
25	    ("hel_gain", [128, 16], F32),
26	    ("cos_in", [128, 1], BF16),
27	    ("sin_in", [128, 1], BF16),
28	    ("turn_by", [128, 4], F32),
29	    ("turned_cos", [128, 128], BF16),
30	    ("turn_all", [128, 128], BF16),
31	])
32	LOW, LOW_END = lay("state", before.LOW_END, [
33	    ("h_h", [128, 16, 24], BF16),
34	    ("squares", [128, 192], BF16),
35	    ("hel_rstd", [24, 1], F32),
36	    ("qkv", [24, 512], BF16),
37	    ("qk_t", [128, 72], BF16),
38	    ("hel_max", [64, 1], F32),
39	    ("hel_sum", [64, 1], F32),
40	    ("weights", [64, 129], F32),
41	    ("shares", [64, 129], BF16),
42	    ("newest", [64, 24], BF16),
43	    ("newest_t", [24, 64], BF16),
44	])
45	assert LOW_END <= whispd.AT["keys_c"]
46	PLACES = STREAM + CONSTS + LOW
~~~

The plan lines show k_cache over wo and wcq, and v_cache over wcq and wco; the check's message gives bank 6 on core 4. Following the diff's shifted hel.dve counts: do the waits and increments over src/ on hel.dve, heads.pe, heads2.pe and cq.pe agree with the new numbers?

~~~text
$ grep -rnE '("hel\.dve"|heads2?\.pe|"cq\.pe"|\.pe"\), 1\)|name \+ "\.pe")' src
src/common/prenorm.py:43:                last.then_inc(k.sem(name + ".pe"), 1)
src/common/prenorm.py:44:    k.dve.wait_ge(k.sem(name + ".pe"), 1)
src/common/prenorm.py:48:    k.act.wait_ge(k.sem(name + ".pe"), 2)
src/whispd/cross_q.py:19:    last.then_inc(k.sem("cq.pe"), 1)
src/whispd/cross_q.py:20:    k.act.wait_ge(k.sem("cq.pe"), 1)
src/whispd/cross_kv.py:30:    chain(k.pe, ps[:, 256:448], [(mem_t[:, c, :], t.wcv[:, c, :]) for c in range(6)]).then_inc(k.sem("kv.pe"), 1)
src/whispd/handover.py:24:        chain(k.pe, k.ps[2 + bank][0:OWN, 0 : hi - lo], [(t.fold24[:], t.slices[:, lo:hi])], opens=True).then_inc(k.sem("hand.pe"), 1)
src/whispd/biases.py:11:    row(k.pe, bank[:, 0:192], ones[0:1, 0:128], t.rows[0:1, first_v : first_v + 192], opens=True).then_inc(k.sem("bias.pe"), 1)
src/whispd/self_attn.py:18:        last.then_inc(k.sem("self.pe"), 1)
src/whispd/out_proj.py:29:        chain(k.pe, k.ps[bank][0:ROWS, 0 : hi - lo], [(mixed[:, j, :], w[:, j, lo:hi]) for j in range(6)]).then_inc(k.sem(name + ".pe"), 1)
src/whispd/out_proj.py:31:    return [(k.ps[bank][0:ROWS, 0 : hi - lo], lo, [(name + ".pe", bank + 1)]) for bank, lo, hi in HALVES]
src/whispd/qkv.py:30:    k.act.wait_ge(k.sem("qkv.pe"), 1)
src/granmoe/combine.py:20:        chain(k.pe, k.ps[n][0:3, :], [(t.fold3[:], t.x2_in[:, 512 * n : 512 * n + 512])], opens=True).then_inc(k.sem("x2.pe"), 1)
src/granmoe/combine.py:35:        chain(k.pe, k.ps[n][0:16, :], [(t.fold16[:], t.y1_in[:, 512 * n : 512 * n + 512])], opens=True).then_inc(k.sem("y1.pe"), 1)
src/helium/tokens.py:10:    turn(k.pe, [(k.pb[2][:, B * c : B * c + B], t.x2[:, c:1024:CHUNKS]) for c in range(CHUNKS)], t.ident).then_inc(k.sem("hel.pe"), 1)
src/helium/tokens.py:17:        k.dve.tensor_tensor(out=t.h_h[:, some, :], in0=x, in1=gain, op=MUL).then_inc(k.sem("hel.dve"), 1)
src/helium/tokens.py:18:    wait(k, k.act, ("hel.dve", 2))
src/helium/tokens.py:24:    chain(k.pe, out, [(t.squares[:, B * c : B * c + B], t.ones_col[:]) for c in range(CHUNKS)], opens=True).then_inc(k.sem("hel.pe"), 1)
src/helium/output.py:9:    wait(k, k.pe, ("hel.dve", 5))
src/helium/output.py:15:    chain(k.pe, k.ps[6][0:B, 0:256], [(t.mix_hall[:, j, :], t.woh[:, j, :]) for j in range(16)]).then_inc(k.sem("hel.pe"), 1)
src/helium/output.py:17:    k.dve.tensor_copy(out=t.y_own[:], in_=k.ps[6][0:B, 0:256]).then_inc(k.sem("hel.dve"), 1)
src/helium/output.py:18:    wait(k, k.pool, ("hel.dve", 15))
src/helium/loads.py:2:READ_OUT = (("heads.pe", 2), ("cq.pe", 1))
src/helium/loads.py:3:READ_OUT2 = (("heads2.pe", 2),)
src/helium/attend.py:11:    wait(k, k.pe, ("hel.dve", 5), ("hel.act", 5))
src/helium/attend.py:13:    chain(k.pe, out, [(t.q_sparse[:, PAIRS * b : PAIRS * b + PAIRS], t.keys_t[:, b, 0:KEYS]) for b in range(B)], opens=True).then_inc(k.sem("hel.pe"), 1)
src/helium/attend.py:15:    t, d, out = k.t, k.sem("hel.dve"), k.ps[2][0:PAIRS, 0:KEYS]
src/helium/attend.py:18:    wait(k, k.act, ("hel.dve", 6))
src/helium/attend.py:28:    wait(k, k.pe, ("hel.dve", 9), ("hel.act", 3))
src/helium/attend.py:29:    turn(k.pe, [(k.pb[3][:, 0:PAIRS], t.shares[:, 0:E]), (k.pb[3][0:B, PAIRS : 2 * PAIRS], t.newest[:])], t.ident).then_inc(k.sem("hel.pe"), 1)
src/helium/attend.py:31:    k.dve.tensor_copy(out=sparse(t.p_sparse), in_=k.pb[3][:, 0:PAIRS].rearrange("s (g b) -> s b g", g=2)[:, 0:B, :]).then_inc(k.sem("hel.dve"), 1)
src/helium/attend.py:32:    k.dve.tensor_copy(out=t.newest_t[:], in_=k.pb[3][0:B, PAIRS : 2 * PAIRS]).then_inc(k.sem("hel.dve"), 1)
src/helium/attend.py:36:    wait(k, k.pe, ("hel.dve", 11))
src/helium/attend.py:39:    chain(k.pe, out, pairs + [(t.newest_t[:], t.qkv[:, 3 * E : 4 * E])], opens=True).then_inc(k.sem("hel.pe"), 1)
src/helium/attend.py:42:        k.dve.tensor_copy(out=t.mix_h[:, E * g : E * g + E], in_=out[32 * g : 32 * g + B, :]).then_inc(k.sem("hel.dve"), 1)
src/helium/attend.py:43:    wait(k, k.pe, ("hel.dve", 13))
src/helium/attend.py:44:    turn(k.pe, [(k.pb[5][0:16, B * j : B * j + B], t.mix_h[:, j:256:16]) for j in range(16)], t.ident).then_inc(k.sem("hel.pe"), 1)
src/helium/attend.py:46:    k.dve.tensor_copy(out=t.mix_ht[:], in_=k.pb[5][0:16, 0 : 16 * B]).then_inc(k.sem("hel.dve"), 1)
src/helium/attend.py:47:    wait(k, k.pool, ("hel.dve", 14))
src/helium/qkv.py:12:        wait(k, pe, ("hel.dve", s // CHUNKS + 1))
(49 lines in all)
~~~

PE's waits before expert 0 are one place for the cure. Following wait from src/common/order.py, imported in src/granmoe/experts.py line 4: what does this helper do with several pairs, so that a PE wait on cache.copied 1 can be added there?

~~~text
$ grep -rnE . src/common/order.py
1:def wait(k, engine, *conditions):
2:    for name, count in conditions:
3:        engine.wait_ge(k.sem(name), count)
~~~

src/common/order.py lines 1-3 turn each pair into a wait_ge, so a PE wait can name cache.copied; that semaphore has one increment, from ACT at src/helium/cache.py line 34. The one worker error printed from check.log names bank 6 with ACT and PE. Question: does a PE wait on cache.copied 1 ahead of expert 0 let the check run through?

The message names PSUM bank 6: ACT's key copy (src/helium/cache.py line 34, n=1) reads it, and PE's wu0 matmul for expert 0 (src/granmoe/experts.py line 24) writes it, unordered. pb[6] and ps[6] share bytes (src/common/arena.py lines 26-30). Before expert 0's first matmuls PE waits for moe.lo 1, since tokens.ORDER starts with slot 0, which DVE makes; ACT's moe.hi is needed at slot 3, after bank 6 was opened. The DVE copies of banks 5 and 7 precede moe.lo on DVE. The change in src/schedule.py set it off by moving cache.keys from behind experts.emit to ahead of granmoe_tokens.turned, so the matmuls now follow the copy, and the wait on cache.copied 1 in src/helium/qkv.py line 25 comes too late for them.

~~~diff
--- a/src/granmoe/experts.py
+++ b/src/granmoe/experts.py
@@ -49,6 +49,7 @@
             last.then_inc(k.sem("moe.y"), 1)
 def emit(k, index):
     order = tokens.ORDER
+    wait(k, k.pe, ("cache.copied", 1))
     products(k, 0, order, index)
     hidden(k, 0)
     for e in range(1, EXPERTS):
~~~

The bank 6 conflict should go, because PE then waits for ACT's copy, whose own waits, cache.turned 2 and mlp.down 2, are raised by earlier PE instructions, so no cycle forms. The check likely passes; a later fault in the helium part remains possible.

~~~text
tile_stack_whispd_granmoe_helium.py: 45 modules, 1501 lines
Relative error of output 0 in the simulator: 4.667e-03
Relative error of output 1 in the simulator: 5.050e-03
Relative error of output 2 in the simulator: 5.989e-03
1 passed
~~~

## Why

The change moves cache.keys in src/schedule.py ahead of experts.emit. ACT's copy at src/helium/cache.py line 34 then reads pb[6], and expert 0's wu0 matmul at src/granmoe/experts.py line 24 writes ps[6], the same bank by src/common/arena.py lines 26-30. That matmul is slot 0's, whose moe.lo count comes from DVE; ACT's moe.hi is first needed at slot 3. Worker 5 raised PsumBankConflict on bank 6, with PE synchronized with ACT through #49 and the copy at #50. Adding only a PE wait on cache.copied 1 before expert 0 made the check pass.

PE writes to bank 6 after ACT's key copy held where a PE wait on cache.copied 1 stood between (rotate in the source before the change, which passes; expert 0 after the fix), and expert 0's write failed without it.

Read before the verdict: src/schedule.py:1-80, src/schedule.py:80-135, src/common/stream.py:1-60, src/granmoe/loads.py:1-25, src/granmoe/experts.py:1-70, src/helium/cache.py:1-45, src/granmoe/tokens.py:1-70, src/common/arena.py:1-40, src/whispd/handover.py:1-50, src/common/exchange.py:1-80.
